# Will this change to a Trainium2 kernel pass its check?

The kernel runs 3 model parts in a row (granite350, mixerl, yuan) on the 8 cores of one Trainium2 chip. It is written with Tile and Bass and kept as a source tree under src/, which a build step joins into one file. The check builds it, runs it in the instruction-level simulator with the race detector on, and compares the outputs with a reference. The source before the change passes.

## The change

~~~diff
--- a/src/order.py
+++ b/src/order.py
@@ -1,37 +1,37 @@
 ORDER = [
-    ("consts",), ("squares", 0), ("scales", 0), ("prepare",), ("turn", 0, 0), ("squares", 1), ("turn", 1, 1), ("project", 0), ("rotate", 0),
-    ("scales", 1), ("squares", 2), ("split", 0), ("squares", 3), ("project", 1), ("rotate", 1), ("turn", 2, 0), ("split", 1), ("others",),
-    ("scales", 2), ("peak", 0, 0), ("row", 0), ("turn", 3, 1), ("peak", 1, 0), ("project", 2), ("rotate", 2), ("row", 1), ("scales", 3),
-    ("score", 0, 0), ("value", 0, 0), ("norm", 0), ("split", 2), ("squares", 4), ("project", 3), ("rotate", 3), ("scales", 4), ("mix", 0),
-    ("peak", 2, 0), ("turn", 4, 0), ("score", 1, 0), ("value", 1, 0), ("send", 0), ("squares", 5), ("norm", 1), ("peak", 2, 1), ("mix", 1),
-    ("split", 3), ("send", 1), ("scales", 5), ("row", 2), ("project", 4), ("rotate", 4), ("score", 2, 0), ("score", 2, 1), ("value", 2, 0),
-    ("value", 2, 1), ("turn", 5, 1), ("norm", 2), ("peak", 3, 0), ("mix", 2), ("split", 4), ("resid", 0), ("peak", 3, 1), ("project", 5),
-    ("rotate", 5), ("row", 3), ("clear", 0), ("send", 2), ("rturn", 0), ("resid", 1), ("turn", 6, 0), ("peak", 4, 0), ("score", 3, 0),
-    ("score", 3, 1), ("value", 3, 0), ("value", 3, 1), ("squares", 6), ("peak", 4, 1), ("split", 5), ("rturn", 1), ("peak", 4, 2), ("resid", 2),
-    ("peak", 4, 3), ("squares", 7), ("scales", 6), ("norm", 3), ("project", 6), ("rotate", 6), ("rturn", 2), ("row", 4), ("mix", 3), ("gscale", 0),
-    ("gate", 0), ("hid", 0), ("peak", 5, 0), ("score", 4, 0), ("score", 4, 1), ("value", 4, 0), ("score", 4, 2), ("value", 4, 1), ("value", 4, 2),
-    ("send", 3), ("hturn", 0), ("scales", 7), ("peak", 5, 1), ("norm", 4), ("turn", 7, 1), ("down", 0), ("dsend", 0), ("peak", 5, 2), ("split", 6),
-    ("mix", 4), ("gscale", 1), ("gate", 1), ("hid", 1), ("peak", 5, 3), ("project", 7), ("rotate", 7), ("hturn", 1), ("row", 5), ("gscale", 2),
-    ("gate", 2), ("hid", 2), ("peak", 6, 0), ("split", 7), ("down", 1), ("dsend", 1), ("peak", 6, 1), ("send", 4), ("hturn", 2), ("peak", 6, 2),
-    ("clear", 1), ("diag", 0), ("fold", 0, 0, 1), ("fold", 0, 1, 0), ("down", 2), ("dsend", 2), ("peak", 6, 3), ("score", 5, 0),
-    ("score", 5, 1), ("value", 5, 0), ("score", 5, 2), ("value", 5, 1), ("value", 5, 2), ("norm", 5), ("clear", 2), ("clear", 3), ("add", 0),
-    ("mstat", 0), ("diag", 1), ("fold", 1, 0, 1), ("fold", 1, 1, 0), ("row", 6), ("resid", 3), ("peak", 7, 0), ("rturn", 3), ("add", 1),
-    ("mstat", 1), ("peak", 7, 1), ("resid", 4), ("mix", 5), ("peak", 7, 2), ("add", 2), ("mstat", 2), ("peak", 7, 3),
-    ("diag", 2), ("fold", 2, 0, 1), ("fold", 2, 1, 0), ("rturn", 4), ("row", 7), ("mvec",), ("gscale", 3), ("gate", 3), ("hid", 3), ("send", 5),
-    ("score", 6, 0), ("score", 6, 1), ("value", 6, 0), ("score", 6, 2), ("value", 6, 1), ("score", 6, 3), ("value", 6, 2), ("value", 6, 3),
-    ("mcenter", 0), ("mscale", 0), ("mcenter", 1), ("mscale", 1), ("mcenter", 2), ("mscale", 2), ("norm", 6), ("diag", 3), ("fold", 3, 0, 1),
-    ("fold", 3, 1, 0), ("hturn", 3), ("mup", 0), ("mup", 1), ("mup", 2), ("down", 3), ("dsend", 3), ("mix", 6), ("mdn",), ("mout",),
-    ("resid", 5), ("gscale", 4), ("gate", 4), ("hid", 4), ("send", 6), ("diag", 4), ("fold", 4, 0, 1), ("fold", 4, 1, 0), ("rturn", 5),
+    ("consts",), ("turn", 0, 0), ("squares", 0), ("scales", 0), ("clear", 0), ("clear", 1), ("clear", 2), ("prepare",), ("turn", 1, 1),
+    ("project", 0), ("clear", 3), ("squares", 1), ("turn", 2, 0), ("scales", 1), ("squares", 2), ("rotate", 0), ("project", 1), ("scales", 2),
+    ("rotate", 1), ("squares", 3), ("project", 2), ("split", 0), ("scales", 3), ("rotate", 2), ("split", 1), ("peak", 0, 0), ("split", 2),
+    ("turn", 3, 1), ("row", 0), ("peak", 1, 0), ("row", 1), ("peak", 2, 0), ("score", 0, 0), ("peak", 2, 1), ("value", 0, 0), ("score", 1, 0),
+    ("norm", 0), ("row", 2), ("others",), ("diag", 0), ("mix", 0), ("value", 1, 0), ("score", 2, 0), ("norm", 1), ("send", 0), ("project", 3),
+    ("score", 2, 1), ("value", 2, 0), ("rotate", 3), ("mix", 1), ("value", 2, 1), ("send", 1), ("squares", 4), ("norm", 2), ("mix", 2),
+    ("turn", 4, 0), ("send", 2), ("squares", 5), ("scales", 4), ("turn", 5, 1), ("scales", 5), ("resid", 0), ("project", 4), ("rturn", 0),
+    ("resid", 1), ("project", 5), ("rturn", 1), ("resid", 2), ("rturn", 2), ("rotate", 4), ("split", 3), ("mvec",), ("gate", 0), ("squares", 6),
+    ("gscale", 0), ("rotate", 5), ("squares", 7), ("gscale", 1), ("hid", 0), ("gate", 1), ("scales", 6), ("gscale", 2), ("hid", 1), ("hturn", 0),
+    ("gate", 2), ("scales", 7), ("hid", 2), ("down", 0), ("hturn", 1), ("mprep",), ("down", 1), ("dsend", 0), ("hturn", 2), ("turn", 6, 0),
+    ("down", 2), ("dsend", 1), ("dsend", 2), ("split", 4), ("project", 6), ("split", 5), ("rotate", 6), ("add", 0), ("fold", 0, 0, 1), ("peak", 3, 0),
+    ("turn", 7, 1), ("add", 1), ("add", 2), ("fold", 0, 1, 0), ("diag", 1), ("split", 6), ("project", 7), ("fold", 1, 0, 1), ("home", 0),
+    ("rotate", 7), ("peak", 3, 1), ("fold", 1, 1, 0), ("diag", 2), ("row", 3), ("split", 7), ("mstat", 0), ("mstat", 1), ("mstat", 2), ("peak", 4, 0),
+    ("score", 3, 0), ("peak", 4, 1), ("fold", 2, 0, 1), ("peak", 4, 2), ("value", 3, 0), ("score", 3, 1), ("peak", 4, 3), ("value", 3, 1),
+    ("mcenter", 0), ("row", 4), ("mcenter", 1), ("score", 4, 0), ("mscale", 0), ("mcenter", 2), ("score", 4, 1), ("mup", 0), ("mscale", 1),
+    ("mup", 1), ("mscale", 2), ("mup", 2), ("norm", 3), ("value", 4, 0), ("mdn",), ("mix", 3), ("value", 4, 1), ("score", 4, 2), ("send", 3),
+    ("value", 4, 2), ("mout",), ("peak", 5, 0), ("fold", 2, 1, 0), ("diag", 3), ("fold", 3, 0, 1), ("norm", 4), ("mbias",), ("peak", 5, 1),
+    ("fold", 3, 1, 0), ("diag", 4), ("mix", 4), ("send", 4), ("fold", 4, 0, 1), ("peak", 5, 2), ("fold", 4, 1, 0), ("diag", 5), ("mcup", 0),
+    ("mdev",), ("mcup", 1), ("mrow",), ("mcup", 2), ("mcor", 0), ("mcup", 3), ("mcor", 1), ("peak", 5, 3), ("mcor", 2), ("mcor", 3), ("mcdn", 0),
+    ("mcdn", 1), ("mcdn", 2), ("fold", 5, 0, 1), ("madd", 0), ("mhand", 0), ("fold", 5, 1, 0), ("diag", 6), ("madd", 1), ("mhand", 1),
+    ("fold", 6, 0, 1), ("madd", 2), ("fold", 6, 1, 0), ("diag", 7), ("row", 5), ("fold", 7, 0, 1), ("peak", 6, 0), ("fold", 7, 1, 0), ("score", 5, 0),
+    ("score", 5, 1), ("value", 5, 0), ("score", 5, 2), ("value", 5, 1), ("peak", 6, 1), ("value", 5, 2), ("peak", 6, 2), ("norm", 5), ("peak", 6, 3),
+    ("mix", 5), ("send", 5), ("row", 6), ("peak", 7, 0), ("score", 6, 0), ("peak", 7, 1), ("score", 6, 1), ("value", 6, 0), ("peak", 7, 2),
+    ("score", 6, 2), ("value", 6, 1), ("score", 6, 3), ("peak", 7, 3), ("value", 6, 2), ("value", 6, 3), ("norm", 6), ("row", 7), ("mix", 6),
     ("score", 7, 0), ("score", 7, 1), ("value", 7, 0), ("score", 7, 2), ("value", 7, 1), ("score", 7, 3), ("value", 7, 2), ("value", 7, 3),
-    ("hturn", 4), ("diag", 5), ("fold", 5, 0, 1), ("fold", 5, 1, 0), ("norm", 7), ("down", 4), ("dsend", 4), ("add", 3), ("mix", 7),
-    ("gscale", 5), ("gate", 5), ("hid", 5), ("resid", 6), ("diag", 6), ("fold", 6, 0, 1), ("fold", 6, 1, 0), ("rturn", 6), ("hturn", 5),
-    ("diag", 7), ("fold", 7, 0, 1), ("fold", 7, 1, 0), ("send", 7), ("add", 4), ("mprep",), ("mdev",), ("mcup", 0), ("mcup", 1), ("mrow",),
-    ("mcor", 0), ("mcup", 2), ("mcor", 1), ("mcup", 3), ("mcor", 2), ("mcor", 3), ("mcdn", 0), ("mcdn", 1), ("resid", 7), ("mcdn", 2), ("mbias",),
-    ("madd", 0), ("rturn", 7), ("gscale", 6), ("gate", 6), ("hid", 6), ("madd", 1), ("mhand", 0), ("mhand", 1), ("home", 0), ("down", 5),
-    ("dsend", 5), ("hturn", 6), ("madd", 2), ("down", 6), ("dsend", 6), ("gscale", 7), ("gate", 7), ("hid", 7), ("hturn", 7), ("down", 7),
-    ("dsend", 7), ("home", 1), ("yscale",), ("ygate", 0), ("yrow",), ("yact", 0), ("ygate", 1), ("yact", 1), ("yhid", 0), ("ygate", 2), ("yact", 2),
+    ("norm", 7), ("mix", 7), ("yscale",), ("ygate", 0), ("yrow",), ("ygate", 1), ("yact", 0), ("yact", 1), ("yhid", 0), ("ygate", 2), ("yact", 2),
     ("yhid", 1), ("ygate", 3), ("yact", 3), ("yhid", 2), ("ygate", 4), ("yact", 4), ("yhid", 3), ("ygate", 5), ("yact", 5), ("yhid", 4), ("yhid", 5),
-    ("ydn", 0, 0), ("add", 5), ("ydn", 0, 1), ("add", 6), ("ydn", 1, 0), ("add", 7), ("home", 2), ("show", 0), ("show", 1), ("show", 2),
-    ("yadd", 0, 0), ("yadd", 0, 1), ("ydn", 1, 1), ("yadd", 1, 0), ("show", 3), ("yadd", 1, 1), ("show", 4),
+    ("ydn", 0, 0), ("ydn", 0, 1), ("ydn", 1, 0), ("yadd", 0, 0), ("ydn", 1, 1), ("yadd", 0, 1), ("resid", 3), ("yadd", 1, 0), ("rturn", 3),
+    ("resid", 4), ("resid", 5), ("yadd", 1, 1), ("rturn", 4), ("send", 6), ("rturn", 5), ("gscale", 3), ("gate", 3), ("hid", 3), ("send", 7),
+    ("hturn", 3), ("gscale", 4), ("gate", 4), ("gscale", 5), ("hid", 4), ("down", 3), ("hturn", 4), ("gate", 5), ("dsend", 3), ("hid", 5),
+    ("down", 4), ("hturn", 5), ("resid", 6), ("down", 5), ("dsend", 4), ("resid", 7), ("add", 3), ("rturn", 6), ("dsend", 5), ("rturn", 7),
+    ("add", 4), ("home", 1), ("gscale", 6), ("gate", 6), ("gscale", 7), ("hid", 6), ("add", 5), ("gate", 7), ("hid", 7), ("hturn", 6), ("down", 6),
+    ("hturn", 7), ("dsend", 6), ("down", 7), ("dsend", 7), ("add", 6), ("add", 7), ("home", 2), ("show", 0), ("show", 1), ("show", 2), ("show", 3),
+    ("show", 4),
 ]
 
~~~

## Review

The change rewrites the ORDER list in src/order.py, moving steps such as ("clear", 0), ("mprep",), ("mvec",), ("home", 0) and the late ("resid", 3). This look, from the name ORDER in the diff, asks where the list is consumed and which step names map to which functions in src.

~~~text
$ grep -rnE 'ORDER|order\.py|"(clear|prepare|mprep|mvec|home|others|send|mhand|dsend|show|add|resid|mbias|diag|fold)"' src
src/schedule.py:7:    "consts": consts.emit, "clear": consts.clear, "home": outputs.send, "show": outputs.show,
src/schedule.py:8:    "prepare": prepare.fold, "others": prepare.others, "squares": scales.squares, "scales": scales.scales,
src/schedule.py:11:    "send": output.send_mix, "resid": output.residual, "rturn": output.turn,
src/schedule.py:12:    "gscale": ffn.scales, "gate": ffn.gate, "hid": ffn.hidden, "hturn": ffn.turn, "down": ffn.down, "dsend": ffn.send_parts, "add": granite_finish.add,
src/schedule.py:13:    "mvec": mixer_prepare.spread, "mstat": norm.stats, "mcenter": norm.center, "mscale": norm.scale, "mup": tokens.up, "mdn": tokens.down,
src/schedule.py:14:    "mout": tokens.hand_out, "mprep": channels.prepare, "mdev": channels.deviations, "mrow": channels.rows, "mcup": channels.up, "mcor": channels.correct,
src/schedule.py:15:    "mbias": channels.add_bias, "mcdn": channels.down,
src/schedule.py:16:    "madd": mixer_finish.add, "mhand": mixer_finish.hand_over,
src/schedule.py:17:    "diag": fold.diagonals, "fold": fold.fold, "yscale": gate.scales, "yrow": gate.rows, "ygate": gate.gate, "yact": gate.activate, "yhid": gate.hidden,
src/schedule.py:27:    for what, *args in order.ORDER:
src/common/kit.py:17:    k.fold = nc.alloc_semaphore("fold")
src/order.py:1:ORDER = [
src/order.py:2:    ("consts",), ("squares", 0), ("scales", 0), ("prepare",), ("turn", 0, 0), ("squares", 1), ("turn", 1, 1), ("project", 0), ("rotate", 0),
src/order.py:3:    ("scales", 1), ("squares", 2), ("split", 0), ("squares", 3), ("project", 1), ("rotate", 1), ("turn", 2, 0), ("split", 1), ("others",),
src/order.py:6:    ("peak", 2, 0), ("turn", 4, 0), ("score", 1, 0), ("value", 1, 0), ("send", 0), ("squares", 5), ("norm", 1), ("peak", 2, 1), ("mix", 1),
src/order.py:7:    ("split", 3), ("send", 1), ("scales", 5), ("row", 2), ("project", 4), ("rotate", 4), ("score", 2, 0), ("score", 2, 1), ("value", 2, 0),
src/order.py:8:    ("value", 2, 1), ("turn", 5, 1), ("norm", 2), ("peak", 3, 0), ("mix", 2), ("split", 4), ("resid", 0), ("peak", 3, 1), ("project", 5),
src/order.py:9:    ("rotate", 5), ("row", 3), ("clear", 0), ("send", 2), ("rturn", 0), ("resid", 1), ("turn", 6, 0), ("peak", 4, 0), ("score", 3, 0),
src/order.py:10:    ("score", 3, 1), ("value", 3, 0), ("value", 3, 1), ("squares", 6), ("peak", 4, 1), ("split", 5), ("rturn", 1), ("peak", 4, 2), ("resid", 2),
src/order.py:13:    ("send", 3), ("hturn", 0), ("scales", 7), ("peak", 5, 1), ("norm", 4), ("turn", 7, 1), ("down", 0), ("dsend", 0), ("peak", 5, 2), ("split", 6),
src/order.py:15:    ("gate", 2), ("hid", 2), ("peak", 6, 0), ("split", 7), ("down", 1), ("dsend", 1), ("peak", 6, 1), ("send", 4), ("hturn", 2), ("peak", 6, 2),
src/order.py:16:    ("clear", 1), ("diag", 0), ("fold", 0, 0, 1), ("fold", 0, 1, 0), ("down", 2), ("dsend", 2), ("peak", 6, 3), ("score", 5, 0),
src/order.py:17:    ("score", 5, 1), ("value", 5, 0), ("score", 5, 2), ("value", 5, 1), ("value", 5, 2), ("norm", 5), ("clear", 2), ("clear", 3), ("add", 0),
src/order.py:18:    ("mstat", 0), ("diag", 1), ("fold", 1, 0, 1), ("fold", 1, 1, 0), ("row", 6), ("resid", 3), ("peak", 7, 0), ("rturn", 3), ("add", 1),
src/order.py:19:    ("mstat", 1), ("peak", 7, 1), ("resid", 4), ("mix", 5), ("peak", 7, 2), ("add", 2), ("mstat", 2), ("peak", 7, 3),
src/order.py:20:    ("diag", 2), ("fold", 2, 0, 1), ("fold", 2, 1, 0), ("rturn", 4), ("row", 7), ("mvec",), ("gscale", 3), ("gate", 3), ("hid", 3), ("send", 5),
src/order.py:22:    ("mcenter", 0), ("mscale", 0), ("mcenter", 1), ("mscale", 1), ("mcenter", 2), ("mscale", 2), ("norm", 6), ("diag", 3), ("fold", 3, 0, 1),
src/order.py:23:    ("fold", 3, 1, 0), ("hturn", 3), ("mup", 0), ("mup", 1), ("mup", 2), ("down", 3), ("dsend", 3), ("mix", 6), ("mdn",), ("mout",),
src/order.py:24:    ("resid", 5), ("gscale", 4), ("gate", 4), ("hid", 4), ("send", 6), ("diag", 4), ("fold", 4, 0, 1), ("fold", 4, 1, 0), ("rturn", 5),
src/order.py:26:    ("hturn", 4), ("diag", 5), ("fold", 5, 0, 1), ("fold", 5, 1, 0), ("norm", 7), ("down", 4), ("dsend", 4), ("add", 3), ("mix", 7),
src/order.py:27:    ("gscale", 5), ("gate", 5), ("hid", 5), ("resid", 6), ("diag", 6), ("fold", 6, 0, 1), ("fold", 6, 1, 0), ("rturn", 6), ("hturn", 5),
src/order.py:28:    ("diag", 7), ("fold", 7, 0, 1), ("fold", 7, 1, 0), ("send", 7), ("add", 4), ("mprep",), ("mdev",), ("mcup", 0), ("mcup", 1), ("mrow",),
src/order.py:29:    ("mcor", 0), ("mcup", 2), ("mcor", 1), ("mcup", 3), ("mcor", 2), ("mcor", 3), ("mcdn", 0), ("mcdn", 1), ("resid", 7), ("mcdn", 2), ("mbias",),
src/order.py:30:    ("madd", 0), ("rturn", 7), ("gscale", 6), ("gate", 6), ("hid", 6), ("madd", 1), ("mhand", 0), ("mhand", 1), ("home", 0), ("down", 5),
src/order.py:31:    ("dsend", 5), ("hturn", 6), ("madd", 2), ("down", 6), ("dsend", 6), ("gscale", 7), ("gate", 7), ("hid", 7), ("hturn", 7), ("down", 7),
src/order.py:32:    ("dsend", 7), ("home", 1), ("yscale",), ("ygate", 0), ("yrow",), ("yact", 0), ("ygate", 1), ("yact", 1), ("yhid", 0), ("ygate", 2), ("yact", 2),
src/order.py:34:    ("ydn", 0, 0), ("add", 5), ("ydn", 0, 1), ("add", 6), ("ydn", 1, 0), ("add", 7), ("home", 2), ("show", 0), ("show", 1), ("show", 2),
src/order.py:35:    ("yadd", 0, 0), ("yadd", 0, 1), ("ydn", 1, 1), ("yadd", 1, 0), ("show", 3), ("yadd", 1, 1), ("show", 4),
~~~

The result showed src/schedule.py:27 walking order.ORDER, with "mprep" bound to channels.prepare at line 14. In the diff ("mprep",) moves from after ("add", 4) to before ("down", 1), and mbias moves ahead of mdev and every mcup. This look, named by that binding, asks what channels.prepare and its companions place, write and wait for.

~~~text
$ cat -n src/mixerl/channels.py | sed -n '1,80p'
1	from src.common import banks, columns, exchange, parts, pe as group, rms
2	from src.common.isa import A, BF, F, P
3	from src.mixerl.config import EPS, TILES
4	def prepare(k, at, left):
5	    nc, m = k.nc, k.t
6	    pe, act, dve, pool = at
7	    nc.tensor.wait_ge(k.load["w_up"], 128)
8	    nc.tensor.wait_ge(*left["columns"])
9	    pair = [banks.take(k, left) for _ in range(2)]
10	    row, col = (k.banks[b] for b in pair)
11	    group.product(nc, row[0:1, :], [(m.colb[:, r : r + 1], m.m_wup[:, r]) for r in range(8)]).then_inc(k.pe, 1)
12	    for j in range(4):
13	        for r in range(8):
14	            mm = nc.tensor.matmul(col[:, j : j + 1], lhsT=m.m_wup[:, r, j * P : j * P + P], rhs=m.colb[:, 8 + r : 9 + r], start=j + r == 0, stop=j + r == 10)
15	    mm.then_inc(k.pe, 1)
16	    nc.scalar.wait_ge(k.pe, pe + 1)
17	    nc.scalar.copy(m.m_srow[0:1, :], row[0:1, :]).then_inc(k.act, 1)
18	    nc.vector.wait_ge(k.pe, pe + 2)
19	    nc.vector.tensor_tensor(out=m.m_bcol[:], in0=col[:, 0:4], in1=columns.cols(k, "b_up", 4), op=A.add).then_inc(k.dve, 1)
20	    left["s row"], left["bias columns"] = (k.act, act + 1), (k.dve, dve + 1)
21	    banks.give(left, pair[0], left["s row"])
22	    banks.give(left, pair[1], left["bias columns"])
23	    return pe + 2, act + 1, dve + 1, pool
24	def up(k, j, at, left):
25	    nc, m = k.nc, k.t
26	    bank = left["m_hid in", j] = banks.take(k, left)
27	    b = k.banks[bank][:, 0 : TILES * P]
28	    nc.tensor.wait_ge(k.h2_in, exchange.PIECE)
29	    for r in range(8):
30	        nc.tensor.matmul(b, lhsT=m.m_wup[:, r, j * P : j * P + P], rhs=m.m_h2g[:, r, 0:192].bitcast(BF), start=r == 0, stop=False)
31	    return at
32	def deviations(k, at, left):
33	    nc, m = k.nc, k.t
34	    pe, act, dve, pool = at
35	    nc.vector.wait_ge(k.h2_in, exchange.PIECE)
36	    for i in range(TILES):
37	        nc.vector.bn_aggr(out=m.m_mv[:, i], in_=m.m_h2g[:, :, 192 + 6 * i : 198 + 6 * i]).then_inc(k.dve, 1)
38	    nc.gpsimd.wait_ge(k.dve, dve + 3)
39	    rms.inverse_root(k, at, m.m_mv[:, :, 1], m.m_rs[:], EPS)
40	    nc.vector.wait_ge(k.dve, dve + 3)
41	    nc.vector.tensor_tensor(out=m.m_nm[:], in0=m.m_sh[:], in1=m.m_mv[:, :, 0], op=A.subtract).then_inc(k.dve, 1)
42	    nc.vector.wait_ge(k.pool, pool + 2)
43	    nc.vector.tensor_copy(m.m_rh[:, 0], m.m_rs[:]).then_inc(k.dve, 1)
44	    nc.vector.wait_ge(k.dve, dve + 5)
45	    nc.vector.tensor_tensor(out=m.m_rh[:, 1], in0=m.m_rs[:], in1=m.m_rh[:, 0], op=A.subtract).then_inc(k.dve, 1)
46	    left["m deviations"] = (k.dve, dve + 6)
47	    return pe, act, dve + 6, pool + 2
48	def rows(k, at, left):
49	    nc, m = k.nc, k.t
50	    pe, act, dve, pool = at
51	    pair = [banks.take(k, left) for _ in range(2)]
52	    b = [k.banks[x] for x in pair]
53	    nc.tensor.wait_ge(*left["m deviations"])
54	    for i in range(TILES):
55	        nc.tensor.matmul(b[0][0:1, i * P : i * P + P], lhsT=m.m_nm[:, i : i + 1], rhs=m.ident[:], start=i == 0, stop=i == TILES - 1)
56	    mm = group.spread(nc, b[1], [[m.m_rh[:, q, i : i + 1] for q in range(2)] for i in range(TILES)], m.ident)
57	    mm.then_inc(k.pe, 1)
58	    nc.scalar.wait_ge(k.pe, pe + 1)
59	    nc.scalar.copy(m.m_nrow[0:1, :], b[0][0:1, 0 : TILES * P]).then_inc(k.act, 1)
60	    nc.scalar.copy(m.m_rows[:], b[1][:, 0 : TILES * P]).then_inc(k.act, 1)
61	    left["n row"], left["r rows"] = (k.act, act + 1), (k.act, act + 2)
62	    banks.give(left, pair[0], left["n row"])
63	    banks.give(left, pair[1], left["r rows"])
64	    return pe + 1, act + 2, dve, pool
65	def correct(k, j, at, left):
66	    nc, m = k.nc, k.t
67	    pe, act, dve, pool = at
68	    bank = left["m_hid in", j]
69	    b, pre = k.banks[bank][:, 0 : TILES * P], m.m_pre[:, j % 2]
70	    nc.tensor.wait_ge(*left["s row"])
71	    nc.tensor.wait_ge(*left["n row"])
72	    nc.tensor.matmul(b, lhsT=m.m_srow[0:1, j * P : j * P + P], rhs=m.m_nrow[0:1, :], start=False, stop=True).then_inc(k.pe, 1)
73	    nc.vector.wait_ge(*left["r rows"])
74	    if j > 1:
75	        nc.vector.wait_ge(*left["hid", j - 2])
76	    nc.vector.wait_ge(k.pe, pe + 1)
77	    nc.vector.tensor_tensor(out=pre, in0=b, in1=m.m_rows[:], op=A.mult).then_inc(k.dve, 1)
78	    nc.scalar.wait_ge(*left["bias columns"])
79	    nc.scalar.wait_ge(k.dve, dve + 1)
80	    nc.scalar.activation(out=m.m_hid[:, j], in_=pre, func=F.Gelu_apprx_tanh, bias=m.m_bcol[:, j : j + 1]).then_inc(k.act, 1)
~~~

channels.prepare takes two banks, waits for k.load["w_up"] and left["columns"], and writes m.m_srow and m.m_bcol after waits for its own products (lines 16 and 18); up keeps its bank for correct, while rows gives both of its banks back. From these tile names, this look asks where m_srow, m_bcol, m_nrow, m_wup and m_h2g are placed in memory.

~~~text
$ grep -rnE 'm_srow|m_bcol|m_nrow|m_rows|m_wup|m_h2g|m_nm\b' src
src/common/arena.py:8:MIXER_W = {"m_wtu": ((3, 512), BF), "m_wtd": ((4, 384), BF), "m_wup": ((8, 512), BF), "m_wdn": ((4, 1024), BF), "m_row": ((3, 128), BF), "m_vec": ((3, 128), BF)}
src/common/arena.py:26:    "m_h2g": ((8, 210), F32), "m_h": ((3, 128), F32), "m_hb": ((3, 128), BF), "m_u": ((4, 128), BF), "m_mv": ((3, 2), F32), "m_rs": ((3,), F32), "m_sh": ((3,), F32),
src/common/arena.py:27:    "m_x2": ((3, 128), F32), "m_xb": ((3, 128), BF), "m_h2t": ((210,), F32), "m_hid": ((4, 384), BF), "m_srow": ((512,), BF), "m_bcol": ((4,), F32),
src/common/arena.py:28:    "m_rh": ((2, 3), BF), "m_nm": ((3,), BF), "m_nrow": ((384,), BF), "m_rows": ((384,), F32), "m_junk": ((2, 128), BF), "y_t": ((130,), F32), "y_g": ((8, 130), F32),
src/common/arena.py:32:MIXER_PRE = {"m_h2g": MIXER["m_h2g"], "m_pre": ((2, 384), F32)}
src/mixerl/tokens.py:62:    exchange.gather(k, m.m_h2g[:], m.m_h2t[:], k.h2_in)
src/mixerl/plan.py:13:    out += [("w_up", None, m.m_wup[:, c], rows("w_c0up")[:, c]) for c in range(8)]
src/mixerl/channels.py:11:    group.product(nc, row[0:1, :], [(m.colb[:, r : r + 1], m.m_wup[:, r]) for r in range(8)]).then_inc(k.pe, 1)
src/mixerl/channels.py:14:            mm = nc.tensor.matmul(col[:, j : j + 1], lhsT=m.m_wup[:, r, j * P : j * P + P], rhs=m.colb[:, 8 + r : 9 + r], start=j + r == 0, stop=j + r == 10)
src/mixerl/channels.py:17:    nc.scalar.copy(m.m_srow[0:1, :], row[0:1, :]).then_inc(k.act, 1)
src/mixerl/channels.py:19:    nc.vector.tensor_tensor(out=m.m_bcol[:], in0=col[:, 0:4], in1=columns.cols(k, "b_up", 4), op=A.add).then_inc(k.dve, 1)
src/mixerl/channels.py:30:        nc.tensor.matmul(b, lhsT=m.m_wup[:, r, j * P : j * P + P], rhs=m.m_h2g[:, r, 0:192].bitcast(BF), start=r == 0, stop=False)
src/mixerl/channels.py:37:        nc.vector.bn_aggr(out=m.m_mv[:, i], in_=m.m_h2g[:, :, 192 + 6 * i : 198 + 6 * i]).then_inc(k.dve, 1)
src/mixerl/channels.py:41:    nc.vector.tensor_tensor(out=m.m_nm[:], in0=m.m_sh[:], in1=m.m_mv[:, :, 0], op=A.subtract).then_inc(k.dve, 1)
src/mixerl/channels.py:55:        nc.tensor.matmul(b[0][0:1, i * P : i * P + P], lhsT=m.m_nm[:, i : i + 1], rhs=m.ident[:], start=i == 0, stop=i == TILES - 1)
src/mixerl/channels.py:59:    nc.scalar.copy(m.m_nrow[0:1, :], b[0][0:1, 0 : TILES * P]).then_inc(k.act, 1)
src/mixerl/channels.py:60:    nc.scalar.copy(m.m_rows[:], b[1][:, 0 : TILES * P]).then_inc(k.act, 1)
src/mixerl/channels.py:72:    nc.tensor.matmul(b, lhsT=m.m_srow[0:1, j * P : j * P + P], rhs=m.m_nrow[0:1, :], start=False, stop=True).then_inc(k.pe, 1)
src/mixerl/channels.py:77:    nc.vector.tensor_tensor(out=pre, in0=b, in1=m.m_rows[:], op=A.mult).then_inc(k.dve, 1)
src/mixerl/channels.py:80:    nc.scalar.activation(out=m.m_hid[:, j], in_=pre, func=F.Gelu_apprx_tanh, bias=m.m_bcol[:, j : j + 1]).then_inc(k.act, 1)
~~~

The result put all the mixer tiles in src/common/arena.py, with m_srow at line 27 in one table and m_h2g repeated in MIXER_PRE at line 32. From that listing, this look asks how the tables are laid out in SBUF and which tiles share offsets.

~~~text
$ cat -n src/common/arena.py | sed -n '1,80p'
1	from types import SimpleNamespace
2	from src.common.isa import BANK, BF, F32, P
3	CONSTS = {
4	    "ident": ((128,), BF), "mask": ((128,), BF), "mask_t": ((2, 128), BF), "ones": ((128,), F32), "neg": ((128,), F32),
5	    "half": ((8,), F32), "onesb": ((128,), BF), "negb": ((128,), BF), "rows": ((128,), BF), "cols": ((45,), F32), "colb": ((16,), BF),
6	}
7	GRANITE_W = {"g_wo": ((8, 128), BF), "g_wgu": ((8, 512), BF), "g_wd": ((2, 1024), BF)}
8	MIXER_W = {"m_wtu": ((3, 512), BF), "m_wtd": ((4, 384), BF), "m_wup": ((8, 512), BF), "m_wdn": ((4, 1024), BF), "m_row": ((3, 128), BF), "m_vec": ((3, 128), BF)}
9	YUAN_W = {"y_w": ((8, 1376), BF), "y_wd": ((6, 2048), BF), "y_stage": ((3, 1376), BF), "y_fold": ((2, 344), F32), "y_dg": ((2, 128), BF)}
10	KEPT = {
11	    "m_bs": ((3, 6), F32), "m_bg": ((3, 8, 6), F32), "g_yall0": ((3, 1024), BF), "g_yall1": ((2, 1024), BF), "g_yall2": ((3, 1024), BF), "m_yall": ((3, 1024), BF),
12	    "g_y": ((8, 128), BF), "m_y": ((3, 128), BF), "g_part": ((3, 1024), BF), "g_parts": ((3, 8, 128), BF),
13	}
14	GRANITE_FRONT = {
15	    "g_x": ((8, 1024), BF), "g_wqkv": ((8, 256), BF), "g_gain": ((8,), BF), "g_ga": ((8,), F32), "g_cs": ((8, 2, 32), BF), "g_rstd": ((8,), F32), "g_xt": ((3, 8, 128), BF), "g_ss": ((8,), F32), "g_csr": ((3, 2, 32), F32), "g_t1": ((3, 2, 32), F32), "g_t2": ((3, 2, 32), F32),
16	    "g_qk": ((3, 192), BF), "g_q": ((8, 2, 128), BF), "g_k": ((1024,), BF), "g_v": ((8, 66), BF), "g_nmx": ((2, 2), F32),
17	    "g_nm": ((2,), BF), "g_p": ((8, 2, 128), BF), "g_rs": ((2,), F32), "g_mixn": ((128,), BF),
18	}
19	GRANITE_FFN = {
20	    "g_xs": ((8, 128), BF), "g_mix": ((8, 128), BF), "g_mixg": ((3, 8, 128), BF), "g_x1n": ((8, 128), F32), "g_x1b": ((2, 128), BF),
21	    "g_junk1": ((8, 128), BF), "g_x1": ((8, 65), F32), "g_x1g": ((3, 8, 65), F32), "g_hr": ((8,), F32), "g_cc": ((8,), F32),
22	    "g_th": ((256,), F32), "g_tmp": ((256,), F32), "g_hid": ((2, 256), BF), "g_hidt": ((2, 128), BF),
23	}
24	JUNK = {"y_w": YUAN_W["y_w"], "g_junk": ((1024,), BF)}
25	MIXER = {
26	    "m_h2g": ((8, 210), F32), "m_h": ((3, 128), F32), "m_hb": ((3, 128), BF), "m_u": ((4, 128), BF), "m_mv": ((3, 2), F32), "m_rs": ((3,), F32), "m_sh": ((3,), F32),
27	    "m_x2": ((3, 128), F32), "m_xb": ((3, 128), BF), "m_h2t": ((210,), F32), "m_hid": ((4, 384), BF), "m_srow": ((512,), BF), "m_bcol": ((4,), F32),
28	    "m_rh": ((2, 3), BF), "m_nm": ((3,), BF), "m_nrow": ((384,), BF), "m_rows": ((384,), F32), "m_junk": ((2, 128), BF), "y_t": ((130,), F32), "y_g": ((8, 130), F32),
29	    "m_parts": ((3, 8, 128), BF),
30	}
31	MIXER_PART = {"m_part": ((3, 1024), BF)}
32	MIXER_PRE = {"m_h2g": MIXER["m_h2g"], "m_pre": ((2, 384), F32)}
33	YUAN = {
34	    "y_hr": ((2,), F32), "y_r": ((2,), F32), "y_rh": ((2, 2), BF), "y_rows": ((256,), F32), "y_gh": ((3, 256), F32), "y_th": ((3, 256), F32),
35	    "y_hid": ((6, 256), BF),
36	}
37	YUAN_PARTS = {"y_part": ((4, 1024), BF), "y_parts": ((4, 8, 128), BF)}
38	YUAN_OUT = {"y_yall0": ((2, 8, 128), BF), "y_yall1": ((2, 8, 128), BF), "y_y": ((2, 2, 128), BF)}
39	LAYOUT = [
40	    ("consts", CONSTS, None), ("granite_w", GRANITE_W, None), ("mixer_w", MIXER_W, None), ("yuan_w", YUAN_W, None), ("kept", KEPT, None),
41	    ("junk", JUNK, "yuan_w"), ("front", GRANITE_FRONT, None), ("ffn", GRANITE_FFN, None), ("mixer", MIXER, "front"), ("mixer_part", MIXER_PART, "front"), ("mixer_pre", MIXER_PRE, "front"), ("yuan", {**MIXER, **YUAN}, "front"), ("yuan_out", YUAN_OUT, "front"),
42	    ("yuan_parts", YUAN_PARTS, "mixer_w"),
43	]
44	SIZE = {BF: 2, F32: 4}
45	def bytes_of(shape, dtype):
46	    n = SIZE[dtype]
47	    for d in shape:
48	        n *= d
49	    return (n + 31) // 32 * 32
50	def offsets():
51	    base, end, out = {}, 0, {}
52	    for region, tensors, on in LAYOUT:
53	        at = base[region] = end if on is None else base[on]
54	        for name, (shape, dtype) in tensors.items():
55	            out[name] = at
56	            at += bytes_of(shape, dtype)
57	        end = max(end, at)
58	    return out, end
59	def slab_of(nc):
60	    return nc.sbuf_tensor("slab", [P, offsets()[1] // 4], F32)
61	def open_slab(nc):
62	    table, size = offsets()
63	    start = nc.sbuf_base - size
64	    assert start % 32 == 0
65	    return SimpleNamespace(
66	        **{name: nc.alloc_sbuf_tensor_at(name, [P, *shape], dtype, offset=start + table[name])
67	           for name, (shape, dtype) in {name: x for _, tensors, _ in LAYOUT for name, x in tensors.items()}.items()})
68	def open_banks(nc):
69	    return [nc.alloc_psum_tensor(f"bank{i}", [P, BANK], F32) for i in range(8)]
~~~

The tables put "mixer" at the base of "front": the sizes of lines 26-27 up to m_hid sum to 16384, so m_srow begins where g_x (8*1024*2 = 16384) ends and g_wqkv begins. The diff puts ("mprep",) before ("project", 6) and ("project", 7). This look asks which steps read or write g_wqkv and g_xt.

~~~text
$ grep -rnE 'g_wqkv|g_xt\b|def (project|turn|fold|prepare|take|give)\b' src
src/common/arena.py:15:    "g_x": ((8, 1024), BF), "g_wqkv": ((8, 256), BF), "g_gain": ((8,), BF), "g_ga": ((8,), F32), "g_cs": ((8, 2, 32), BF), "g_rstd": ((8,), F32), "g_xt": ((3, 8, 128), BF), "g_ss": ((8,), F32), "g_csr": ((3, 2, 32), F32), "g_t1": ((3, 2, 32), F32), "g_t2": ((3, 2, 32), F32),
src/common/banks.py:1:def take(k, left):
src/common/banks.py:6:def give(left, bank, ready):
src/common/columns.py:4:def turn(k, bank, at):
src/common/pe.py:5:def turn(nc, out, blocks, ident):
src/granite350/output.py:30:def turn(k, t, at, left):
src/granite350/front.py:4:def turn(k, t, on_act, at, left):
src/granite350/front.py:8:    b, to = k.banks[bank][:].bitcast(BF), m.g_xt[:, s].rearrange("p c n -> p (c n)")
src/granite350/front.py:21:def project(k, t, at, left):
src/granite350/front.py:29:    group.product(nc, qkv, [(m.g_xt[:, s, c], m.g_wqkv[:, c]) for c in range(8)]).then_inc(k.pe, 1)
src/granite350/plan.py:27:        yield "w_qkv", None, m.g_wqkv[:, :, a:b], g[n].rearrange("(p c) n -> p c n", p=P)
src/granite350/ffn.py:34:def turn(k, t, at, left):
src/granite350/prepare.py:3:def fold(k, at, left):
src/granite350/prepare.py:12:        w, gain = m.g_wqkv[:, c], m.g_ga[:, c : c + 1]
src/mixerl/channels.py:4:def prepare(k, at, left):
src/yuan/fold.py:15:def fold(k, c, h, on_pe, at, left):
~~~

The result showed src/granite350/front.py:29 reading m.g_wqkv for all c from 0 to 7 in project, with writers at plan.py:27 and prepare.py:12. This look, named by that grep, asks which waits project and turn place on the tensor, scalar and vector engines, and so whether mprep's writes come ordered before projects 6 and 7.

~~~text
$ cat -n src/granite350/front.py | sed -n '1,60p'
1	from src.common import banks, pe as group
2	from src.common.isa import A, BF, F, P
3	SLOTS = 3
4	def turn(k, t, on_act, at, left):
5	    nc, m, s = k.nc, k.t, t % SLOTS
6	    pe, act, dve, pool = at
7	    bank = left["front", t] = banks.take(k, left)
8	    b, to = k.banks[bank][:].bitcast(BF), m.g_xt[:, s].rearrange("p c n -> p (c n)")
9	    nc.tensor.wait_ge(*left["ident"])
10	    nc.tensor.wait_ge(k.load[f"x{t}"], 16)
11	    group.turn(nc, b, [m.g_x[:, t, c::8] for c in range(8)], m.ident).then_inc(k.pe, 1)
12	    if not on_act:
13	        nc.vector.wait_ge(k.pe, pe + 1)
14	        nc.vector.tensor_copy(to, b).then_inc(k.dve, 1)
15	        left["x turned", t] = (k.dve, dve + 1)
16	        return pe + 1, act, dve + 1, pool
17	    nc.scalar.wait_ge(k.pe, pe + 1)
18	    nc.scalar.copy(to, b).then_inc(k.act, 1)
19	    left["x turned", t] = (k.act, act + 1)
20	    return pe + 1, act + 1, dve, pool
21	def project(k, t, at, left):
22	    nc, m, s = k.nc, k.t, t % SLOTS
23	    pe, act, dve, pool = at
24	    qkv = k.banks[left["front", t]][:, 0:256]
25	    rstd = m.g_rstd[:, t : t + 1]
26	    nc.tensor.wait_ge(*left["x turned", t])
27	    for folded in left["w_qkv"]:
28	        nc.tensor.wait_ge(*folded)
29	    group.product(nc, qkv, [(m.g_xt[:, s, c], m.g_wqkv[:, c]) for c in range(8)]).then_inc(k.pe, 1)
30	    nc.gpsimd.wait_ge(*left["rstd", t])
31	    if t >= SLOTS:
32	        nc.gpsimd.wait_ge(*left["bank read", t - SLOTS])
33	    nc.gpsimd.wait_ge(k.load["cs0" if t < 3 else "cs1"], 32)
34	    nc.gpsimd.tensor_scalar(out=m.g_csr[:, s], in0=m.g_cs[:, t], scalar1=rstd, scalar2=None, op0=A.mult).then_inc(k.pool, 1)
35	    left["projected", t], left["scaled tables", t] = (k.pe, pe + 1), (k.pool, pool + 1)
36	    return pe + 1, act, dve, pool + 1
37	def rotate(k, t, at, left):
38	    nc, m, s = k.nc, k.t, t % SLOTS
39	    pe, act, dve, pool = at
40	    qkv = k.banks[left["front", t]][:, 0:256]
41	    nc.vector.wait_ge(*left["scaled tables", t])
42	    nc.vector.wait_ge(*left["projected", t])
43	    z = qkv[:, 0:192].rearrange("p (h s n) -> p h s n", h=3, s=2)
44	    cos = m.g_csr[:, s, 0:1].unsqueeze(1).broadcast_to([P, 3, 2, 32])
45	    nc.vector.wait_ge(*left["rotation"])
46	    nc.vector.tensor_tensor(out=m.g_t1[:], in0=z, in1=cos, op=A.mult).then_inc(k.dve, 1)
47	    sin = m.g_csr[:, s, 1:2].broadcast_to([P, 3, 32])
48	    for half in range(2):
49	        nc.vector.scalar_tensor_tensor(out=m.g_t2[:, :, half], in0=z[:, :, 1 - half], scalar=2.0 * half - 1.0, in1=sin, op0=A.mult, op1=A.mult).then_inc(k.dve, 1)
50	    nc.vector.wait_ge(k.dve, dve + 3)
51	    nc.vector.tensor_tensor(out=m.g_qk[:, s].rearrange("p (h s n) -> p h s n", h=3, s=2), in0=m.g_t1[:], in1=m.g_t2[:], op=A.add).then_inc(k.dve, 1)
52	    left["bank read", t] = (k.dve, dve + 3)
53	    left["rotated", t] = left["rotation"] = (k.dve, dve + 4)
54	    return pe, act, dve + 4, pool
55	def split(k, t, at, left):
56	    nc, m, s = k.nc, k.t, t % SLOTS
57	    pe, act, dve, pool = at
58	    b = k.banks[left["front", t]]
59	    bank = b[:].bitcast(BF)
60	    nc.scalar.wait_ge(*left["rstd", t])
~~~

The same grep listed banks.take at src/common/banks.py:1 and banks.give at line 6, which channels.prepare uses to hand back its two banks with the ticks of the m_srow and m_bcol writes. This look asks which engine waits for those ticks when a bank is taken again.

~~~text
$ cat -n src/common/banks.py | sed -n '1,30p'
1	def take(k, left):
2	    (bank, ready), *rest = left["free"]
3	    left["free"] = tuple(rest)
4	    k.nc.tensor.wait_ge(*ready)
5	    return bank
6	def give(left, bank, ready):
7	    left["free"] += ((bank, ready),)
~~~

front.py:29 reads g_wqkv behind waits on "x turned" and left["w_qkv"]; banks.py:4 makes the tensor engine wait for the giver. Ordering of m_srow before project 6 stays open. The clear steps also move earlier: ("clear", 0) to ("clear", 2) to before ("prepare",), and ("clear", 3) to just after ("project", 0). This look asks where clear is defined and who waits for it.

~~~text
$ grep -rnE 'clear|CLEAR|w_up|"w_qkv"|"columns"|h2_in' src
src/schedule.py:7:    "consts": consts.emit, "clear": consts.clear, "home": outputs.send, "show": outputs.show,
src/common/kit.py:16:    k.y1_in, k.h2_in, k.yt_in = (nc.alloc_semaphore(n) for n in ("y1_in", "h2_in", "yt_in"))
src/common/consts.py:26:def clear(k, i, at, left):
src/order.py:9:    ("rotate", 5), ("row", 3), ("clear", 0), ("send", 2), ("rturn", 0), ("resid", 1), ("turn", 6, 0), ("peak", 4, 0), ("score", 3, 0),
src/order.py:16:    ("clear", 1), ("diag", 0), ("fold", 0, 0, 1), ("fold", 0, 1, 0), ("down", 2), ("dsend", 2), ("peak", 6, 3), ("score", 5, 0),
src/order.py:17:    ("score", 5, 1), ("value", 5, 0), ("score", 5, 2), ("value", 5, 1), ("value", 5, 2), ("norm", 5), ("clear", 2), ("clear", 3), ("add", 0),
src/granite350/output.py:37:    nc.scalar.wait_ge(*left["columns"])
src/granite350/front.py:27:    for folded in left["w_qkv"]:
src/granite350/plan.py:7:    "granite350_w_gate": (None, ALL), "granite350_w_up": (None, ALL), "granite350_w_down": (ALL, None), "granite350_g_m": (ALL,),
src/granite350/plan.py:10:SETS = {"w_qkv": 3, "g_a": 1, "cs0": 2, "cs1": 2, "xs": 1, "rows": 8, "w_o": 1, "w_gu": 2, "w_d": 1, **{f"x{t}": 1 for t in range(8)}}
src/granite350/plan.py:27:        yield "w_qkv", None, m.g_wqkv[:, :, a:b], g[n].rearrange("(p c) n -> p c n", p=P)
src/granite350/plan.py:31:    for n, a in (("w_gate", 0), ("w_up", 256)):
src/granite350/prepare.py:9:        engine.wait_ge(k.load["w_qkv"], 48)
src/granite350/prepare.py:17:    left["w_qkv"] = (k.dve, dve + 6), (k.act, act + 3)
src/granite350/prepare.py:25:    left["columns"] = (k.dve, at[2])
src/granite350/prepare.py:26:    banks.give(left, bank, left["columns"])
src/mixerl/tokens.py:50:    nc.scalar.wait_ge(*left["columns"])
src/mixerl/tokens.py:62:    exchange.gather(k, m.m_h2g[:], m.m_h2t[:], k.h2_in)
src/mixerl/plan.py:5:SETS = {"vec": 3, "w_tu": 3, "w_td": 2, "w_up": 8, "w_dn": 8}
src/mixerl/plan.py:13:    out += [("w_up", None, m.m_wup[:, c], rows("w_c0up")[:, c]) for c in range(8)]
src/mixerl/channels.py:7:    nc.tensor.wait_ge(k.load["w_up"], 128)
src/mixerl/channels.py:8:    nc.tensor.wait_ge(*left["columns"])
src/mixerl/channels.py:28:    nc.tensor.wait_ge(k.h2_in, exchange.PIECE)
src/mixerl/channels.py:35:    nc.vector.wait_ge(k.h2_in, exchange.PIECE)
src/yuan/plan.py:4:SPEC = {"yuan_w_gate": (None, ALL), "yuan_w_up": (None, ALL), "yuan_w_down": (ALL, None)}
src/yuan/plan.py:11:            for i, n in enumerate(("yuan_w_gate", "yuan_w_up")):
src/yuan/fold.py:8:    nc.gpsimd.wait_ge(*left["columns"])
src/yuan/fold.py:19:        engine.wait_ge(*left["diagonals", c] if on_pe else left["columns"])
~~~

The grep put clear at src/common/consts.py:26 and no semaphore of that name; channels.prepare waits for w_up and left["columns"], the latter set at granite350/prepare.py:25. This look, from the moved ("clear", i) steps, asks which bytes clear writes and whether another tile lies there.

~~~text
$ cat -n src/common/consts.py | sed -n '1,50p'
1	from src.common.isa import A
2	FAR = -(2.0**100)
3	def emit(k, at, left):
4	    nc, t = k.nc, k.t
5	    pe, act, dve, pool = at
6	    nc.vector.memset(t.half[:], -0.5).then_inc(k.dve, 1)
7	    nc.vector.memset(t.ones[:], 1.0).then_inc(k.dve, 1)
8	    nc.vector.memset(t.neg[:], FAR).then_inc(k.dve, 1)
9	    nc.vector.wait_ge(k.dve, dve + 2)
10	    nc.vector.tensor_copy(t.onesb[:], t.ones[:]).then_inc(k.dve, 1)
11	    nc.vector.wait_ge(k.dve, dve + 3)
12	    nc.vector.tensor_copy(t.negb[:], t.neg[:]).then_inc(k.dve, 1)
13	    nc.gpsimd.wait_ge(k.dve, dve + 4)
14	    nc.gpsimd.affine_select(out=t.ident[:], in_=t.onesb[:], pattern=[[-1, 128]], compare_op=A.is_equal, fill=0.0, base=0, channel_multiplier=1).then_inc(k.pool, 1)
15	    nc.gpsimd.wait_ge(k.dve, dve + 5)
16	    nc.gpsimd.affine_select(out=t.mask[:], in_=t.negb[:], pattern=[[1, 128]], compare_op=A.is_gt, fill=0.0, base=0, channel_multiplier=-1).then_inc(k.pool, 1)
17	    for h in range(2):
18	        nc.gpsimd.affine_select(out=t.mask_t[:, h], in_=t.negb[:], pattern=[[-1, 128]], compare_op=A.is_gt, fill=0.0, base=0, channel_multiplier=1).then_inc(k.pool, 1)
19	    nc.vector.memset(t.g_k[64:128, :], 0.0).then_inc(k.dve, 1)
20	    nc.vector.memset(t.g_q[64:128], 0.0).then_inc(k.dve, 1)
21	    nc.vector.wait_ge(k.dve, dve + 6)
22	    nc.vector.memset(t.g_k[64:65, :], 1.0).then_inc(k.dve, 1)
23	    nc.vector.memset(t.g_v[:, :, 64:65], 1.0).then_inc(k.dve, 1)
24	    left["ident"], left["masks"], left["operands"] = (k.pool, pool + 1), (k.pool, pool + 4), (k.dve, dve + 9)
25	    return pe, act, dve + 9, pool + 4
26	def clear(k, i, at, left):
27	    k.nc.vector.memset((k.t.g_yall0, k.t.g_yall1, k.t.g_yall2, k.t.m_yall)[i][:], 0.0).then_inc(k.dve, 1)
28	    k.nc.gpsimd.wait_ge(k.dve, at[2] + 1)
29	    return at[0], at[1], at[2] + 1, at[3]
~~~

clear memsets g_yall0 to g_yall2 and m_yall, which lie in the unshared "kept" region, so placing it earlier overwrites no overlaid tile. In the new list, project 6 comes after mprep, down 1, hturn 2, turn 6 and down 2. This look, from those bound ffn steps, asks which engine copies hturn and what the tensor engine then waits for.

~~~text
$ cat -n src/granite350/ffn.py | sed -n '16,68p'
16	    nc.tensor.wait_ge(k.x1_in[s], exchange.PIECE * (t // SLOTS + 1))
17	    pair = left["gate banks", t] = [None, None]
18	    for half, c in enumerate((0, HIDDEN)):
19	        bank = pair[half] = banks.take(k, left)
20	        group.product(nc, k.banks[bank][:, 0:HIDDEN], [(x[r], m.g_wgu[:, r, c : c + HIDDEN]) for r in range(8)]).then_inc(k.pe, 1)
21	    left["gates", t] = pe
22	    left["x1 read", t] = (k.pe, pe + 2)
23	    return pe + 2, act, dve, pool
24	def hidden(k, t, at, left):
25	    m, pe, pool = k.t, left["gates", t], left["gate scales", t]
26	    if t > 0:
27	        k.nc.scalar.wait_ge(*left["hidden", t - 1])
28	    g, u = (k.banks[b][:, 0:HIDDEN] for b in left["gate banks", t])
29	    at = swiglu.activate(k, at, g, u, m.g_hr[:, t : t + 1], m.g_cc[:, t : t + 1], m.g_th[:], m.g_tmp[:], m.g_hid[:, t % 2], (pool - 1, pool, pe + 1, pe + 2))
30	    left["hidden", t] = (k.dve, at[2])
31	    for bank, ready in zip(left["gate banks", t], (at[2] - 1, at[2])):
32	        banks.give(left, bank, (k.dve, ready))
33	    return at
34	def turn(k, t, at, left):
35	    nc, m = k.nc, k.t
36	    pe, act, dve, pool = at
37	    bank = banks.take(k, left)
38	    b = k.banks[bank][:].bitcast(BF)[:, 0:HIDDEN]
39	    nc.tensor.wait_ge(*left["hidden", t])
40	    group.turn(nc, b, [m.g_hid[:, t % 2, j * P : j * P + P] for j in range(2)], m.ident).then_inc(k.pe, 1)
41	    nc.scalar.wait_ge(k.pe, pe + 1)
42	    nc.scalar.copy(m.g_hidt[:].rearrange("p j n -> p (j n)"), b).then_inc(k.act, 1)
43	    left["turned", t] = (k.act, act + 1)
44	    banks.give(left, bank, left["turned", t])
45	    return pe + 1, act + 1, dve, pool
46	def down(k, t, at, left):
47	    nc, m = k.nc, k.t
48	    pe, act, dve, pool = at
49	    nc.tensor.wait_ge(k.load["w_d"], 16)
50	    nc.tensor.wait_ge(*left["turned", t])
51	    pair = left["down banks", t] = [None, None]
52	    for half in range(2):
53	        b = pair[half] = banks.take(k, left)
54	        group.product(nc, k.banks[b][:], [(m.g_hidt[:, j], m.g_wd[:, j, half * 512 : half * 512 + 512]) for j in range(2)]).then_inc(k.pe, 1)
55	    left["down", t] = pe + 2
56	    return pe + 2, act, dve, pool
57	def send_parts(k, t, at, left):
58	    at = parts.spread(k, "g", t, at, left["down banks", t], left, left["down", t])
59	    if t + SLOTS < TILES:
60	        k.nc.gpsimd.wait_ge(*left["x1 read", t])
61	        k.nc.gpsimd.wait_ge(*left["scales read", t])
62	        exchange.credit(k, k.x1_ok[t % SLOTS])
63	    return at
~~~

hturn copies on scalar (ffn.py:42) behind mprep's m_srow copy, and down waits for that tick (line 50), so down 2 orders the m_srow write before project 6 on the tensor engine. The overwrite is ordered, not racing. This look asks how the simulator reports a read of SBUF bytes last written through another tensor.

~~~text
$ grep -rnE 'another tensor|uninitialized|unwritten|stale|overlapping tensor|last.writ' lib/concourse
(library or docs, not printed)
~~~

The result did not show how reads of another tensor's bytes are reported; it pointed to check_uninitialized_reads, a CoreConfig field that defaults to True at timeline_sim.py line 176 and is named again at line 287, beside CoreSim. This look, from that name, asks whether that check also covers bytes that another tensor has since claimed.

~~~text
$ grep -rnE 'check_uninitialized_reads|owner_of|ownership|belongs to|owned by|claimed|overwritten by|clobber' lib/concourse
(library or docs, not printed)
~~~

The last lines did not show whether the read check tracks which tensor last wrote a byte, so the form of the report stays likely, not read. What was read is that mprep overwrites live g_wqkv bytes before projects 6 and 7. Also open: bank supply, the w_up load and the cross-core order. Does the check stop at that read?

## Verdict

1. The diff moves ("mprep",) ahead of ("project", 6) and ("project", 7); before, it followed both.
2. arena.py:41 places "mixer" on "front". Lines 26-27: 6720+1536+768+1024+32+32+32+1536+768+864+3072 = 16384, the start of m_srow. Line 15: g_x takes 8*1024*2 = 16384, so g_wqkv starts there. m_srow (1024 bytes, partition 0) covers g_wqkv c=0 and c=1; m_bcol at 17408 covers the first 8 BF16 columns of c=2.
3. channels.py:17 and 19 write both tiles. The waits of prepare do not cover later projections. Formerly the list order protected the weights.
4. front.py:29 reads g_wqkv for c=0..7 in projects 6 and 7, now after the overwrite.
5. It is no race: hturn 2 copies on scalar after m_srow (ffn.py:42) and down 2 waits for it (line 50); turn 6 copies on vector after m_bcol (front.py:14) and project 6 waits (line 26).
6. clear is closed: consts.py:27 touches tiles of the unshared "kept" region.
7. Open: bank supply, w_up's queue, and cross-core waits; these likely hold.
8. The weightiest risk fires: projects 6 and 7 read bytes that now belong to m_srow and m_bcol. NaN from low halves of F32 m_bcol is the likely alternative report.

Forecast: bad read.

## The check

~~~text
tile_stack_granite350_mixerl_yuan.py: 38 modules, 1256 lines
E   concourse.bass_interp.WorkerFailure: Worker process crashed during simulation: 1 (exit code 1), 2 (exit code 1), 3 (exit code 1), 4 (exit code 1), 5 (exit code 1), 6 (exit code 1), 7 (exit code 1), 8 (exit code 1)
E   Worker 1 raised RuntimeError: Attempt to read data for sbuf tensor timed_kernel/g_wqkv_131 (id: 44) accessed memory that's potentially conflicting with
E     - timed_kernel/m_srow_175 (debug: Some(OpDebugInfo(OpDebugInfoData { op_name: None, tensorizer_id: None, filename: Some("tile_stack_granite350_mixerl_yuan.py"), lineno: Some(1210), bass_funcname: Some("common_arena__open_slab"), kernel_name: Some("test_tile_stack_granite350_mixerl_yuan:timed_kernel"), 
E    [len(self.mem_ids) = 111]
E   caused by RuntimeError: in instruction I-1315: OpDebugInfo(OpDebugInfoData { op_name: None, tensorizer_id: None, filename: Some("tile_stack_granite350_mixerl_yuan.py"), lineno: Some(238), bass_funcname: Some("common_pe__product"), kernel_name: Some("test_tile_stack_granite350_mixerl_yuan:timed_kernel"), 
E   (The other workers' errors are in this exception's `raised`, and on stderr.)
1 failed
~~~

## Finding the cause

The run stopped at a read of g_wqkv that conflicts with m_srow, in instruction I-1315 under common_pe__product, so the overwrite by the earlier mprep is confirmed. This look asks whether check.log names any other tensor pair or any other failing instruction among the workers.

~~~text
$ grep -rnE 'conflicting|raised RuntimeError|  - timed_kernel|in instruction' check.log
17:RuntimeError: in instruction I-1315: OpDebugInfo(OpDebugInfoData { op_name: None, tensorizer_id: None, filename: Some("tile_stack_granite350_mixerl_yuan.py"), lineno: Some(238), bass_funcname: Some("common_pe__product"), kernel_name: Some("test_tile_stack_granite350_mixerl_yuan:tim
33:RuntimeError: Attempt to read data for sbuf tensor timed_kernel/g_wqkv_131 (id: 44) accessed memory that's potentially conflicting with
37:RuntimeError: in instruction I-1315: OpDebugInfo(OpDebugInfoData { op_name: None, tensorizer_id: None, filename: Some("tile_stack_granite350_mixerl_yuan.py"), lineno: Some(238), bass_funcname: Some("common_pe__product"), kernel_name: Some("test_tile_stack_granite350_mixerl_yuan:tim
53:RuntimeError: Attempt to read data for sbuf tensor timed_kernel/g_wqkv_131 (id: 44) accessed memory that's potentially conflicting with
57:RuntimeError: in instruction I-1315: OpDebugInfo(OpDebugInfoData { op_name: None, tensorizer_id: None, filename: Some("tile_stack_granite350_mixerl_yuan.py"), lineno: Some(238), bass_funcname: Some("common_pe__product"), kernel_name: Some("test_tile_stack_granite350_mixerl_yuan:tim
73:RuntimeError: Attempt to read data for sbuf tensor timed_kernel/g_wqkv_131 (id: 44) accessed memory that's potentially conflicting with
77:RuntimeError: in instruction I-1315: OpDebugInfo(OpDebugInfoData { op_name: None, tensorizer_id: None, filename: Some("tile_stack_granite350_mixerl_yuan.py"), lineno: Some(238), bass_funcname: Some("common_pe__product"), kernel_name: Some("test_tile_stack_granite350_mixerl_yuan:tim
93:RuntimeError: Attempt to read data for sbuf tensor timed_kernel/g_wqkv_131 (id: 44) accessed memory that's potentially conflicting with
97:RuntimeError: in instruction I-1315: OpDebugInfo(OpDebugInfoData { op_name: None, tensorizer_id: None, filename: Some("tile_stack_granite350_mixerl_yuan.py"), lineno: Some(238), bass_funcname: Some("common_pe__product"), kernel_name: Some("test_tile_stack_granite350_mixerl_yuan:tim
113:RuntimeError: Attempt to read data for sbuf tensor timed_kernel/g_wqkv_131 (id: 44) accessed memory that's potentially conflicting with
117:RuntimeError: in instruction I-1315: OpDebugInfo(OpDebugInfoData { op_name: None, tensorizer_id: None, filename: Some("tile_stack_granite350_mixerl_yuan.py"), lineno: Some(238), bass_funcname: Some("common_pe__product"), kernel_name: Some("test_tile_stack_granite350_mixerl_yuan:ti
133:RuntimeError: Attempt to read data for sbuf tensor timed_kernel/g_wqkv_131 (id: 44) accessed memory that's potentially conflicting with
[cut]
~~~

The printed lines name g_wqkv as the tensor read and I-1315 as the instruction each time; the other tensor is not in this listing, whose end is cut. The cure is a later place for ("mprep",), after ("project", 7), which must still have two banks free. This look asks which steps take and give banks.

~~~text
$ grep -rnE 'banks\.(take|give)|"free"' src
src/schedule.py:24:    left = {"free": tuple((b, (k.pe, 0)) for b in range(8))}
src/common/parts.py:26:    banks.give(left, pair[0], (k.dve, dve + 1))
src/common/parts.py:27:    banks.give(left, pair[1], (k.act, act + 1))
src/common/parts.py:35:    bank = banks.take(k, left)
src/common/banks.py:2:    (bank, ready), *rest = left["free"]
src/common/banks.py:3:    left["free"] = tuple(rest)
src/common/banks.py:7:    left["free"] += ((bank, ready),)
src/granite350/output.py:14:    bank = banks.take(k, left)
src/granite350/output.py:27:    banks.give(left, bank, (k.dve, dve + 1))
src/granite350/output.py:33:    bank = banks.take(k, left)
src/granite350/output.py:40:    banks.give(left, bank, (k.act, act + 1))
src/granite350/front.py:7:    bank = left["front", t] = banks.take(k, left)
src/granite350/front.py:71:    banks.give(left, left["front", t], left["qk", t])
src/granite350/finish.py:10:    banks.give(left, bank, left["y0", t])
src/granite350/ffn.py:19:        bank = pair[half] = banks.take(k, left)
src/granite350/ffn.py:32:        banks.give(left, bank, (k.dve, ready))
src/granite350/ffn.py:37:    bank = banks.take(k, left)
src/granite350/ffn.py:44:    banks.give(left, bank, left["turned", t])
src/granite350/ffn.py:53:        b = pair[half] = banks.take(k, left)
src/granite350/prepare.py:23:    bank = banks.take(k, left)
src/granite350/prepare.py:26:    banks.give(left, bank, left["columns"])
src/granite350/attend.py:10:    number = banks.take(k, left)
src/granite350/attend.py:28:    banks.give(left, number, (k.dve, dve))
src/granite350/attend.py:38:    number = banks.take(k, left)
src/granite350/attend.py:47:    banks.give(left, number, left["row", t])
src/granite350/attend.py:54:    keys, bank = pairs(t)[p], banks.take(k, left)
src/granite350/attend.py:68:    banks.give(left, bank, left["weights", t, p])
src/granite350/attend.py:74:        left["mixed in", t] = banks.take(k, left)
src/granite350/attend.py:104:    banks.give(left, left["mixed in", t], left["mix", t])
src/mixerl/tokens.py:8:        left["m_u in"] = banks.take(k, left)
src/mixerl/tokens.py:21:    banks.give(left, left["m_u in"], left["u", 3])
src/mixerl/tokens.py:26:    bank = banks.take(k, left)
src/mixerl/tokens.py:43:    banks.give(left, bank, (k.dve, dve + 5))
src/mixerl/tokens.py:53:        bank = banks.take(k, left)
src/mixerl/tokens.py:59:        banks.give(left, bank, (k.act, act + q + 1))
src/mixerl/channels.py:9:    pair = [banks.take(k, left) for _ in range(2)]
src/mixerl/channels.py:21:    banks.give(left, pair[0], left["s row"])
src/mixerl/channels.py:22:    banks.give(left, pair[1], left["bias columns"])
src/mixerl/channels.py:26:    bank = left["m_hid in", j] = banks.take(k, left)
src/mixerl/channels.py:51:    pair = [banks.take(k, left) for _ in range(2)]
(58 lines in all)
~~~

The result shows channels.prepare taking two banks at line 9 and returning both at lines 21-22, and front banks going back at front.py:71; 58 lines exist, so the list is partial. This look, from the diff's ORDER, asks for the exact lines of src/order.py around mprep, project 7 and split 7.

~~~text
$ cat -n src/order.py | sed -n '9,24p'
9	    ("resid", 1), ("project", 5), ("rturn", 1), ("resid", 2), ("rturn", 2), ("rotate", 4), ("split", 3), ("mvec",), ("gate", 0), ("squares", 6),
10	    ("gscale", 0), ("rotate", 5), ("squares", 7), ("gscale", 1), ("hid", 0), ("gate", 1), ("scales", 6), ("gscale", 2), ("hid", 1), ("hturn", 0),
11	    ("gate", 2), ("scales", 7), ("hid", 2), ("down", 0), ("hturn", 1), ("mprep",), ("down", 1), ("dsend", 0), ("hturn", 2), ("turn", 6, 0),
12	    ("down", 2), ("dsend", 1), ("dsend", 2), ("split", 4), ("project", 6), ("split", 5), ("rotate", 6), ("add", 0), ("fold", 0, 0, 1), ("peak", 3, 0),
13	    ("turn", 7, 1), ("add", 1), ("add", 2), ("fold", 0, 1, 0), ("diag", 1), ("split", 6), ("project", 7), ("fold", 1, 0, 1), ("home", 0),
14	    ("rotate", 7), ("peak", 3, 1), ("fold", 1, 1, 0), ("diag", 2), ("row", 3), ("split", 7), ("mstat", 0), ("mstat", 1), ("mstat", 2), ("peak", 4, 0),
15	    ("score", 3, 0), ("peak", 4, 1), ("fold", 2, 0, 1), ("peak", 4, 2), ("value", 3, 0), ("score", 3, 1), ("peak", 4, 3), ("value", 3, 1),
16	    ("mcenter", 0), ("row", 4), ("mcenter", 1), ("score", 4, 0), ("mscale", 0), ("mcenter", 2), ("score", 4, 1), ("mup", 0), ("mscale", 1),
17	    ("mup", 1), ("mscale", 2), ("mup", 2), ("norm", 3), ("value", 4, 0), ("mdn",), ("mix", 3), ("value", 4, 1), ("score", 4, 2), ("send", 3),
18	    ("value", 4, 2), ("mout",), ("peak", 5, 0), ("fold", 2, 1, 0), ("diag", 3), ("fold", 3, 0, 1), ("norm", 4), ("mbias",), ("peak", 5, 1),
19	    ("fold", 3, 1, 0), ("diag", 4), ("mix", 4), ("send", 4), ("fold", 4, 0, 1), ("peak", 5, 2), ("fold", 4, 1, 0), ("diag", 5), ("mcup", 0),
20	    ("mdev",), ("mcup", 1), ("mrow",), ("mcup", 2), ("mcor", 0), ("mcup", 3), ("mcor", 1), ("peak", 5, 3), ("mcor", 2), ("mcor", 3), ("mcdn", 0),
21	    ("mcdn", 1), ("mcdn", 2), ("fold", 5, 0, 1), ("madd", 0), ("mhand", 0), ("fold", 5, 1, 0), ("diag", 6), ("madd", 1), ("mhand", 1),
22	    ("fold", 6, 0, 1), ("madd", 2), ("fold", 6, 1, 0), ("diag", 7), ("row", 5), ("fold", 7, 0, 1), ("peak", 6, 0), ("fold", 7, 1, 0), ("score", 5, 0),
23	    ("score", 5, 1), ("value", 5, 0), ("score", 5, 2), ("value", 5, 1), ("peak", 6, 1), ("value", 5, 2), ("peak", 6, 2), ("norm", 5), ("peak", 6, 3),
24	    ("mix", 5), ("send", 5), ("row", 6), ("peak", 7, 0), ("score", 6, 0), ("peak", 7, 1), ("score", 6, 1), ("value", 6, 0), ("peak", 7, 2),
~~~

Line 11 of src/order.py holds ("mprep",), while ("project", 6) stands at line 12 and ("project", 7) at line 13; both front banks return by ("split", 7) at line 14. m_srow is first read by ("mcor", 0) at line 20. Does mprep placed straight after ("split", 7) remove the conflict, and does the check print another?

The message names a read of g_wqkv whose bytes were last written through m_srow. arena.py:41 places region "mixer" at the base of "front", and the sizes put m_srow at offset 16384, where g_wqkv also begins; m_bcol at 17408 lies in g_wqkv too. channels.py:17 and 19 write those tiles, and no wait in channels.prepare covers later projections. The change set ("mprep",) at src/order.py:11, ahead of ("project", 6) at line 12 and ("project", 7) at line 13, so front.py:29 read overwritten weights; the old list had mprep after both. Placed after ("split", 7), the products of mprep follow project 7 on the tensor engine, and both writes wait for those products (channels.py:16 and 18).

~~~diff
--- a/src/order.py
+++ b/src/order.py
@@ -8,10 +8,10 @@
     ("turn", 4, 0), ("send", 2), ("squares", 5), ("scales", 4), ("turn", 5, 1), ("scales", 5), ("resid", 0), ("project", 4), ("rturn", 0),
     ("resid", 1), ("project", 5), ("rturn", 1), ("resid", 2), ("rturn", 2), ("rotate", 4), ("split", 3), ("mvec",), ("gate", 0), ("squares", 6),
     ("gscale", 0), ("rotate", 5), ("squares", 7), ("gscale", 1), ("hid", 0), ("gate", 1), ("scales", 6), ("gscale", 2), ("hid", 1), ("hturn", 0),
-    ("gate", 2), ("scales", 7), ("hid", 2), ("down", 0), ("hturn", 1), ("mprep",), ("down", 1), ("dsend", 0), ("hturn", 2), ("turn", 6, 0),
+    ("gate", 2), ("scales", 7), ("hid", 2), ("down", 0), ("hturn", 1), ("down", 1), ("dsend", 0), ("hturn", 2), ("turn", 6, 0),
     ("down", 2), ("dsend", 1), ("dsend", 2), ("split", 4), ("project", 6), ("split", 5), ("rotate", 6), ("add", 0), ("fold", 0, 0, 1), ("peak", 3, 0),
     ("turn", 7, 1), ("add", 1), ("add", 2), ("fold", 0, 1, 0), ("diag", 1), ("split", 6), ("project", 7), ("fold", 1, 0, 1), ("home", 0),
-    ("rotate", 7), ("peak", 3, 1), ("fold", 1, 1, 0), ("diag", 2), ("row", 3), ("split", 7), ("mstat", 0), ("mstat", 1), ("mstat", 2), ("peak", 4, 0),
+    ("rotate", 7), ("peak", 3, 1), ("fold", 1, 1, 0), ("diag", 2), ("row", 3), ("split", 7), ("mprep",), ("mstat", 0), ("mstat", 1), ("mstat", 2), ("peak", 4, 0),
     ("score", 3, 0), ("peak", 4, 1), ("fold", 2, 0, 1), ("peak", 4, 2), ("value", 3, 0), ("score", 3, 1), ("peak", 4, 3), ("value", 3, 1),
     ("mcenter", 0), ("row", 4), ("mcenter", 1), ("score", 4, 0), ("mscale", 0), ("mcenter", 2), ("score", 4, 1), ("mup", 0), ("mscale", 1),
     ("mup", 1), ("mscale", 2), ("mup", 2), ("norm", 3), ("value", 4, 0), ("mdn",), ("mix", 3), ("value", 4, 1), ("score", 4, 2), ("send", 3),
~~~

The conflict between g_wqkv and m_srow should be gone, because projects 6 and 7 precede mprep on the tensor engine. The kernel likely passes; the remaining doubt lies in the late ("send", 6) and ("send", 7) and in cross-core waits, which were not read.

~~~text
tile_stack_granite350_mixerl_yuan.py: 38 modules, 1256 lines
Relative error of output 0 in the simulator: 1.579e-03
Relative error of output 1 in the simulator: 3.446e-03
Relative error of output 2 in the simulator: 4.530e-03
1 passed
~~~

The fix was run again with one part left out at a time (lines of the changed kernel):
- src/order.py:11: needed; without it: E   concourse.bass_interp.WorkerFailure: Worker process crashed during simulation: 1 (exit code 1), 2 (exit code 1), 3 (exit code 1), 4 (exit code 1), 5 (exit code 1), 6 (exit code 1), 7 (exit code 1)
- src/order.py:14: needed; without it: E   KeyError: 's row'

## Why

src/common/arena.py:41 bases region "mixer" on "front", and the tile sizes put m_srow at offset 16384, where g_wqkv also starts; m_bcol, at 17408, lies inside g_wqkv too. The change put ("mprep",) ahead of ("project", 6) and ("project", 7), so src/mixerl/channels.py:17 and 19 wrote over weights that src/granite350/front.py:29 still had to read. The failed run names a read of g_wqkv potentially conflicting with m_srow; its message does not say which projection I-1315 belongs to and names no conflict with m_bcol. Moving ("mprep",) to just after ("split", 7), with the rest of the changed order kept, passed. In these runs, the order with mprep before projects 6 and 7 failed, while those with mprep after both, in the source before the change and in the version that passed, held.

Read before the verdict: src/mixerl/channels.py:1-80, src/common/arena.py:1-80, src/granite350/front.py:1-60, src/common/banks.py:1-30, src/common/consts.py:1-50, src/granite350/ffn.py:16-68.
